# Will this change to a Trainium2 kernel pass its check?

The kernel runs 3 model parts in a row (qformer, siglip, santa) on the 8 cores of one Trainium2 chip. It is written with Tile and Bass and kept as a source tree under src/, which a build step joins into one file. The check builds it, runs it in the instruction-level simulator with the race detector on, and compares the outputs with a reference. The source before the change passes.

## The change

~~~diff
--- a/src/schedule.py
+++ b/src/schedule.py
@@ -111,13 +111,13 @@
         st.after(s.y.got[1])
         santa_load.cache(k, "v_past", t.v_nat, st)
         last(k, s, t)
-        st.after(t.h.all[1])
+        natural(k, "y1_rows", s.y1T, s.y1, 9, (6, 7))
+        santa.new_tokens(k, t)
+        k.x.gather_rows("y1", k.y1_all[:, :], s.y1[:], behind=t.h.all[1])
+        santa.queries_half(k, t)
+        st.after(t.q_got)
         for i in range(2):
             santa_load.half(k, st, "w_o", t.w_o, i)
-        santa.new_tokens(k, t)
-        santa.queries_half(k, t)
-        natural(k, "y1_rows", s.y1T, s.y1, 9, (6, 7))
-        k.x.gather_rows("y1", k.y1_all[:, :], s.y1[:], behind=t.q_got)
         santa.attention_half(k, t)
         store(k, k.outs[0], k.y0_all)
         store(k, k.outs[1], k.y1_all)
~~~

## Review

The change moves the y1 transposes ahead of the token work and the y1 gather between the token and the query work, and places the w_o loads behind t.q_got. This look at src/schedule.py asks what surrounds the changed lines and which helpers and semaphores they name.

~~~text
$ cat -n src/schedule.py | sed -n '60,135p'
60	    k = State(tc, ins, outs)
61	    m, st = k.memory, k.stream
62	    p, s, t = QformerPlan(m), SiglipPlan(m), SantaPlan(m)
63	    with tc.manual_schedule():
64	        halves = [*p.x, p.y, *s.x, s.y, t.h]
65	        names = ["k", "v", "mix0", "mix1", "y0", "s_mix", "y1", "t_res", "t_q", "t_mix", "t_y", *[n for h in halves for n in h.names()]]
66	        k.x = Exchanges(k, names, [*p.shared(), *s.shared(), *t.shared(), k.y0_all, k.y1_all])
67	        setup(k, p)
68	        qformer_load.first(k, p, st)
69	        qformer.self_half(k, p)
70	        st.after(p.mix_got[0])
71	        qformer_load.cross(k, p, st)
72	        qformer_load.later_vectors(k, k.stack3)
73	        more_vectors(k, "vectors3", k.nc.sync, k.stack3)
74	        qformer.first_out(k, p)
75	        extra = [*siglip_load.vectors(k, k.stack4), *santa_load.vectors(k, t, k.stack4)]
76	        more_vectors(k, "vectors4", k.nc.sync, k.stack4, extra)
77	        siglip_load.out_rest(k, st)
78	        qformer.cross_queries(k, p)
79	        st.after(p.v)
80	        qformer_load.late(k, p, st)
81	        santa_load.loads(k, t, st, ("w_k",))
82	        qformer.cross_half(k, p)
83	        st.after(p.mix_got[1])
84	        qformer_load.ffn_weights(k, p, st)
85	        qformer.second_out(k, p)
86	        st.after(p.x[1].all[1])
87	        siglip_load.loads(k, s, st)
88	        siglip_load.up_rest(k, s, st)
89	        qformer.ffn(k, p)
90	        pack(k, s)
91	        st.after(p.y.got[1])
92	        siglip_load.out_weights(k, s, st, slice(0, 4))
93	        siglip_load.down_rest(k, s, st)
94	        between(k, p, s)
95	        st.after(s.x[0].all[1])
96	        siglip_load.out_weights(k, s, st, slice(4, 8))
97	        siglip_load.up_weights(k, s, st)
98	        siglip.attention(k, s)
99	        natural(k, "y0_rows", p.y0T, p.y0, 6, (3,))
100	        st.after(s.mix_got)
101	        siglip_load.down_weights(k, s, st)
102	        santa_load.loads(k, t, st, ("w_v",))
103	        siglip.out(k, s)
104	        st.after(s.x[1].all[1])
105	        santa_load.cache(k, "k_past", t.k_nat, st)
106	        for i in range(2):
107	            santa_load.half(k, st, "w_q", t.w_q, i)
108	        k.x.gather_rows("y0", k.y0_all[:, :], p.y0[:], behind=s.x[1].all[1])
109	        siglip.ffn(k, s)
110	        santa.turn_keys(k, t)
111	        st.after(s.y.got[1])
112	        santa_load.cache(k, "v_past", t.v_nat, st)
113	        last(k, s, t)
114	        st.after(t.h.all[1])
115	        for i in range(2):
116	            santa_load.half(k, st, "w_o", t.w_o, i)
117	        santa.new_tokens(k, t)
118	        santa.queries_half(k, t)
119	        natural(k, "y1_rows", s.y1T, s.y1, 9, (6, 7))
120	        k.x.gather_rows("y1", k.y1_all[:, :], s.y1[:], behind=t.q_got)
121	        santa.attention_half(k, t)
122	        store(k, k.outs[0], k.y0_all)
123	        store(k, k.outs[1], k.y1_all)
124	        santa.out_half(k, t)
125	        santa.store(k, t, outs[2])
126	        k.x.close()
~~~

The schedule lines named t.q_got, t.h.all, s.y1 and w_o without defining them. This look asks which files across src/ define or use q_got, y1 and w_o, and which lines define gather_rows, natural and half.

~~~text
$ grep -rnE 'q_got|y1T|\by1\b|y1_rows|\bw_o\b|def gather_rows|def natural|def half|def after' src
src/schedule.py:56:        santa_residual.enter(k, sec, t, s.y1T, siglip.close(k, sec, s))
src/schedule.py:65:        names = ["k", "v", "mix0", "mix1", "y0", "s_mix", "y1", "t_res", "t_q", "t_mix", "t_y", *[n for h in halves for n in h.names()]]
src/schedule.py:116:            santa_load.half(k, st, "w_o", t.w_o, i)
src/schedule.py:119:        natural(k, "y1_rows", s.y1T, s.y1, 9, (6, 7))
src/schedule.py:120:        k.x.gather_rows("y1", k.y1_all[:, :], s.y1[:], behind=t.q_got)
src/common/rows_out.py:3:def natural(k, name, srcT, nat, n, banks):
src/common/stream.py:24:    def after(self, buffer):
src/common/exchange.py:19:    def gather_rows(self, name, got, given, behind):
src/qformer/layer.py:22:        ps, a = project(k, s, lambda c: p.w_o[:, c, :], lambda c: p.mix_got[0][:, c, :], 8, 6, 0)
src/qformer/plan.py:17:        self.w_o, self.w_co = (p(n, [128, 8, 768], BF) for n in ("w_o", "w_co"))
src/qformer/load.py:28:def half(k, st, name, pair, i, run=RUN):
src/qformer/load.py:37:    out_weights(k, "w_o", p.w_o, st)
src/santa/layer.py:6:        for view, value in ((p.q_got[:, 8:16, :], 0.0), (p.kT[:, 12 * 321 :], 0.0), (p.mix_all[:, 8:11, :], 0.0)):
src/santa/layer.py:21:    k.x.scatter("t_q", p.q_got[:, 0:8, :], p.q_give[:])
src/santa/layer.py:41:            ins = nc.tensor.matmul(ps, lhsT=mix[:, 0:128, h], rhs=p.w_o[h // 8][:, h % 8, :], start=False, stop=h == 15)
src/santa/plan.py:9:        self.w_q, self.w_o = ([p(f"t_{n}{i}", [128, 8, 256], BF) for i in range(2)] for n in ("w_q", "w_o"))
src/santa/plan.py:18:        self.q_give, self.q_got = p("t_q_give", [128, 8, 24], BF), p("t_q_got", [128, 16, 24], BF)
src/santa/plan.py:26:        return [self.res_got, *self.h.all, self.q_got, self.mix_all, self.y_all]
src/santa/attention.py:11:    q = lambda b, n: p.q_got[:].rearrange("p r (h b) -> p (r h) b", b=12)[:, 0:n, b]
src/santa/load.py:10:def half(k, st, name, pair, i, queue=None):
src/santa/residual.py:6:def enter(k, s, p, y1T, tokens):
src/santa/residual.py:13:    layer_norm(k, s, y1T[:, :, 0:12], [first], 9, 7, 12, EPS, lambda lo, hi: wide("t_g_a", 12, lo, hi), 1, CUTS, emit, fill)
src/santa/residual.py:23:        a = s.pool.did(nc.gpsimd.tensor_copy(give[:, i, to, :], y1T[:, src, 0:12]))
src/siglip/layer.py:19:        ps, a = project(k, s, lambda c: p.w_o[c // 4][:, c % 4, :] if c < 8 else p.w_o[1][:, 4, :], lambda c: p.mix_got[:, c, :], 9, 9, 0)
src/siglip/layer.py:38:        return s.dve.did(k.nc.vector.tensor_tensor(p.y1T[:, :, lo:hi], ps[:, :, lo:hi], p.xb[:, :, lo:hi], ALU.add))
src/siglip/plan.py:17:        self.w_o = [p("s_w_o0", [128, 4, 1152], BF), p("s_w_o1", [128, 5, 1152], BF)]
src/siglip/plan.py:19:        self.y1T = p("s_y1T", [128, 9, 32], BF)
src/siglip/plan.py:20:        self.y1 = p("s_y1", [32, 1152], BF)
src/siglip/load.py:23:    t = p.w_o[cores.start // 4]
~~~

The grep showed src/common/exchange.py with gather_rows at line 19. This look asks on which engine, queue and semaphores gather_rows and scatter work, and what behind= does.

~~~text
$ cat -n src/common/exchange.py | sed -n '1,26p'
1	ALL = [list(range(8))]
2	class Exchanges:
3	    def __init__(self, k, names, shared):
4	        self.k = k
5	        self.manager = k.tc.collective(replica_groups=ALL, shared_outs=[t[:] for t in shared], sems=len(names))
6	        self.c = self.manager.__enter__()
7	        self.sem = dict(zip(names, self.c.sems))
8	    def _send(self, name, got, given, **pattern):
9	        inc = self.c.remote_dma_broadcast_einops(got, given, remote_sem=self.sem[name], **pattern)
10	        self.c.wait_inc(self.sem[name], inc, acquire=[got])
11	    def scatter_heads(self, name, got, given, rest):
12	        inc = self.c.remote_dma_broadcast_einops(got[:, 0:8, :], given[:], remote_sem=self.sem[name], rearrange="R p S f -> S p R f")
13	        for h in range(2):
14	            out, src = got[64 * h : 64 * h + 64, 8, :], rest[32 * h : 32 * h + 8, :, :]
15	            inc += self.c.remote_dma_broadcast_einops(out, src, remote_sem=self.sem[name], rearrange="R p S f -> S (R p) f")
16	        self.c.wait_inc(self.sem[name], inc, acquire=[got[:]])
17	    def gather(self, name, got, given):
18	        self._send(name, got, given, repeat="R p f -> S p R f")
19	    def gather_rows(self, name, got, given, behind):
20	        gpsimd = self.k.nc.gpsimd
21	        gpsimd.keepalive_nop([gpsimd.lower_ap(behind[:])])
22	        self._send(name, got, given, repeat="R p f -> S (R p) f")
23	    def scatter(self, name, got, given):
24	        self._send(name, got, given, rearrange="R p S f -> S p R f")
25	    def close(self):
26	        self.manager.__exit__(None, None, None)
~~~

The grep placed after at src/common/stream.py line 24. This look asks what after() does to the loads that follow and which queue they are issued on.

~~~text
$ cat -n src/common/stream.py | sed -n '1,25p'
1	SLOTS = 8
2	RUN = 768
3	def chunks(n, run=RUN):
4	    parts = -(-n // run)
5	    cuts = [n * i // parts for i in range(parts + 1)]
6	    return [slice(a, b) for a, b in zip(cuts, cuts[1:])]
7	class Stream:
8	    def __init__(self, k):
9	        self.k, self.turn, self.gate = k, 0, None
10	        self.ring = [k.tc.alloc_semaphore(f"ring{i}") for i in range(SLOTS)]
11	    def take(self):
12	        self.turn += 1
13	        return self.ring[(self.turn - 1) % SLOTS]
14	    def load(self, tensor, *parts, reads=(), run=RUN, queue=None):
15	        sem, queue = self.take(), queue or self.k.nc.sync
16	        gate, self.gate = self.gate, None
17	        tensors = [t[:] for t in (tensor, gate, *reads) if t is not None]
18	        pieces = [(v[..., c], x[..., c]) for v, x in parts for c in chunks(v.shape[-1], run)]
19	        with self.k.tc.tile_critical(name=f"load{self.turn}", done={(sem, 16 * len(pieces)): tensors}):
20	            if gate is not None:
21	                queue.keepalive_nop([queue.lower_ap(gate[:])])
22	            for view, source in pieces:
23	                queue.dma_start(out=view, in_=source).then_inc(sem, 16)
24	    def after(self, buffer):
25	        self.gate = buffer
~~~

The grep placed natural at src/common/rows_out.py line 3. This look asks which engines and PSUM banks natural uses.

~~~text
$ cat -n src/common/rows_out.py | sed -n '1,14p'
1	from src.common.lines import Section
2	from src.common.turn import turn_back
3	def natural(k, name, srcT, nat, n, banks):
4	    with Section(k, name) as s:
5	        for i, b in enumerate(range(0, n, 8)):
6	            m = min(8, n - b)
7	            ps, ins = turn_back(k, [srcT[:, b + j, :] for j in range(m)], banks[i], 32)
8	            a = s.pe.did(ins)
9	            s.act.wait(a)
10	            s.act.did(k.nc.scalar.copy(nat[:, 128 * b : 128 * (b + m)], ps))
11	def store(k, out, rows):
12	    src = rows.rearrange("(r i) f -> r i f", i=32)
13	    k.nc.sync.dma_start(out=out[0:96, :].rearrange("(r i) f -> r i f", i=12), in_=src[:, 0:12, :])
14	    k.nc.sync.dma_start(out=out[96:256, :].rearrange("(r i) f -> r i f", i=20), in_=src[:, 12:32, :])
~~~

The grep showed the t_q scatter at src/santa/layer.py line 21. This look asks what new_tokens, queries_half, attention_half and out_half do, and in what order.

~~~text
$ cat -n src/santa/layer.py | sed -n '1,46p'
1	from src.common.lines import Section
2	from src.common.warm import warm
3	from src.santa import attention, keys, projections
4	def turn_keys(k, p):
5	    with Section(k, "t_keys") as s:
6	        for view, value in ((p.q_got[:, 8:16, :], 0.0), (p.kT[:, 12 * 321 :], 0.0), (p.mix_all[:, 8:11, :], 0.0)):
7	            s.pool.settle()
8	            s.pool.did(k.nc.gpsimd.memset(view, value))
9	        keys.turn(k, s, p, (3, 4, 5, 6))
10	def new_tokens(k, p):
11	    with Section(k, "t_key") as s:
12	        projections.new_token(k, s, p)
13	    k.stream.load(k.v_rows, (k.v_rows[:, :], p.v_new[:]), reads=[p.v_new])
14	    row = k.v_rows[:, :].unsqueeze(0)
15	    k.stream.load(p.v_nat, (p.v_nat[80:81, :, 3, :], row), reads=[k.v_rows])
16	def queries_half(k, p):
17	    with Section(k, "t_queries") as s:
18	        s.dve.touch(p.q_give[:, :, 0:12])
19	        s.act.touch(p.q_give[:, :, 12:24])
20	        projections.queries(k, s, p)
21	    k.x.scatter("t_q", p.q_got[:, 0:8, :], p.q_give[:])
22	def attention_half(k, p):
23	    with Section(k, "t_attention") as s:
24	        s.act.touch(p.pT, k.attn.recip)
25	        s.dve.touch(k.attn.maxes, p.diag, p.mix_give)
26	        attention.run(k, s, p)
27	        warm(k, 14)
28	    k.x.gather("t_mix", p.mix_all[:, 0:8, :], p.mix_give[:])
29	def out_half(k, p):
30	    nc, ones, ident = k.nc, k.consts.ones, k.consts.ident
31	    with Section(k, "t_out") as s:
32	        s.dve.touch(p.y)
33	        ps = k.arena.bank(0)[:, 0:256]
34	        nc.tensor.matmul(ps, lhsT=ones[0:1, :], rhs=p.rows[:, 128:384], start=True, stop=False)
35	        res = p.res_got[:].rearrange("p c (b i) -> p (c b) i", i=2)
36	        for i in range(2):
37	            nc.tensor.matmul(ps[0:96, 128 * i : 128 * i + 128], lhsT=res[:, :, i], rhs=ident[:], start=False, stop=False)
38	        warm(k, 6)
39	        mix = p.mix_all[:].rearrange("p c (b h) -> p (c b) h", h=16)
40	        for h in range(16):
41	            ins = nc.tensor.matmul(ps, lhsT=mix[:, 0:128, h], rhs=p.w_o[h // 8][:, h % 8, :], start=False, stop=h == 15)
42	        s.dve.wait(s.pe.did(ins))
43	        s.dve.did(nc.vector.tensor_copy(p.y[:], ps[0:96, :]))
44	    k.x.gather("t_y", p.y_all[:], p.y[:])
45	def store(k, p, out):
46	    k.nc.sync.dma_start(out=out.rearrange("b (s c) -> b s c", s=8), in_=p.y_all[:])
~~~

The exchange lines showed that gather_rows puts a keepalive_nop of behind on gpsimd before a remote broadcast into k.y1_all. This look at lines 1 to 59 of src/schedule.py asks where y1_all is placed and what last runs before the gather.

~~~text
$ cat -n src/schedule.py | sed -n '1,59p'
1	from src.common.arena import BF, Arena
2	from src.common.attend import Scratch
3	from src.common.consts import Consts
4	from src.common.exchange import Exchanges
5	from src.common.lines import Section
6	from src.common.norm import Norm
7	from src.common.rows_out import natural, store
8	from src.common.setup import more_vectors, setup
9	from src.common.stream import Stream
10	from src.common.warm import Warm
11	from src.common.vectors import Columns, Stack
12	from src.qformer import layer as qformer
13	from src.qformer import load as qformer_load
14	from src.qformer.plan import Plan as QformerPlan
15	from src.santa import layer as santa
16	from src.santa import load as santa_load
17	from src.santa import residual as santa_residual
18	from src.santa.plan import Plan as SantaPlan
19	from src.siglip import layer as siglip
20	from src.siglip import load as siglip_load
21	from src.siglip import residual as siglip_residual
22	from src.siglip.pack import pack
23	from src.siglip.plan import Plan as SiglipPlan
24	class Memory:
25	    def __init__(self, a):
26	        self.kept = a.region("kept", 25 * 1024)
27	        self.early = a.region("early", 42752)
28	        self.outs = a.region("outs", 24576)
29	        self.siglip = a.region("siglip", 29120)
30	        self.siglip_out = a.region("siglip_out", 20736)
31	        self.work = a.region("work", 62 * 1024)
32	        self.last = self.work.again(36 * 1024)
33	class State:
34	    def __init__(self, tc, ins, outs):
35	        self.tc, self.nc, self.ins, self.outs = tc, tc.nc, ins, outs
36	        self.arena = Arena(self.nc)
37	        self.memory = m = Memory(self.arena)
38	        put = m.kept.put
39	        self.sems = {n: tc.alloc_semaphore("line_" + n) for n in ("pe", "act", "dve", "pool")}
40	        self.consts, self.norm, self.attn = Consts(self, put), Norm(put), Scratch(put)
41	        self.stack, self.stack2, self.stack3, self.stack4 = (Stack(put, f"stack{i}", n) for i, n in enumerate((3, 19, 39, 100)))
42	        columns = Columns(self.stack, self.stack2, self.stack3, self.stack4)
43	        self.col, self.wide, self.cols, self.col16 = columns.col, columns.wide, columns.cols, columns.col16
44	        self.stream, self.warm = Stream(self), Warm(put, BF)
45	        self.y0_all = self.nc.dram_tensor("y0_all", [256, 768], BF)
46	        self.y1_all = self.nc.dram_tensor("y1_all", [256, 1152], BF)
47	        self.v_rows = self.nc.dram_tensor("v_rows", [12, 128], BF)
48	        self.w_rest = self.nc.dram_tensor("w_rest", [128, 1152], BF)
49	def between(k, p, s):
50	    with Section(k, "q_end") as sec:
51	        a = qformer.close(k, sec, p)
52	        siglip_residual.enter(k, sec, s, p.y0T, a)
53	    s.x[0].send(k)
54	def last(k, s, t):
55	    with Section(k, "s_end") as sec:
56	        santa_residual.enter(k, sec, t, s.y1T, siglip.close(k, sec, s))
57	    t.h.send(k)
58	    k.x.scatter("t_res", t.res_got[:], t.res_give[:].rearrange("p (s f) -> p s f", s=8))
59	def run(tc, ins, outs):
~~~

The Santa layer showed calls to projections.new_token and projections.queries. This look at src/santa/projections.py asks which engines and PSUM banks they use.

~~~text
$ cat -n src/santa/projections.py | sed -n '1,32p'
1	from concourse import mybir
2	from src.common.matmul import chain
3	from src.santa.keys import view
4	ALU = mybir.AluOpType
5	ACT = mybir.ActivationFunctionType
6	def new_token(k, s, p):
7	    nc, pe = k.nc, s.pe
8	    ps = k.arena.bank(2)[:, 0:12]
9	    a = pe.did(chain(nc, ps, [(p.w_k[:, j, :], p.h_own[:, j, :]) for j in range(16)]))
10	    s.dve.wait(a)
11	    s.dve.did(nc.vector.tensor_scalar(view(p)[:, :, 320], ps, k.col("t_b_k"), None, ALU.add))
12	    ps = k.arena.bank(3)[0:12, 0:128]
13	    chain(nc, ps, [(p.h_own[:, j, :], p.w_v[:, j, :]) for j in range(16)], stop=False)
14	    a = pe.did(nc.tensor.matmul(ps, lhsT=k.consts.ones[0:1, 0:12], rhs=p.rows[:, 0:128], start=False, stop=True))
15	    s.act.wait(a)
16	    s.act.did(nc.scalar.copy(p.v_new[:], ps))
17	    p.b_q.make(k, s, lambda j, i: p.w_q[j // 8][:, j % 8, 128 * i : 128 * i + 128], 16, "t_b_a", [(0, 2, 128, "t_b_q", 0)], 4)
18	def queries(k, s, p):
19	    nc = k.nc
20	    marks = []
21	    for h in range(2):
22	        ps = k.arena.bank(4 + h)[:, 0:96]
23	        a = s.pe.did(chain(nc, ps, [(p.w_q[j // 8][:, j % 8, 128 * h : 128 * h + 128], p.h.block(j)) for j in range(16)]))
24	        out, src = p.q_give[:, :, 12 * h : 12 * h + 12], ps.rearrange("p (c b) -> p c b", b=12)
25	        bias = p.b_q.col(h)
26	        if h:
27	            s.act.wait(a)
28	            marks.append(s.act.did(nc.scalar.activation(out, src, ACT.Identity, bias=bias)))
29	        else:
30	            s.dve.wait(a)
31	            marks.append(s.dve.did(nc.vector.tensor_scalar(out, src, bias, None, ALU.add)))
32	    s.hand(p.q_give, *marks)
~~~

The rows_out lines showed natural relying on Section, with an Act wait on the PE count. This look at src/common/lines.py asks what Section orders at its borders and how tiles are acquired and released.

~~~text
$ cat -n src/common/lines.py | sed -n '1,49p'
1	import re
2	class Line:
3	    def __init__(self, engine, sem):
4	        self.engine, self.sem, self.n = engine, sem, 0
5	    def did(self, ins):
6	        ins.then_inc(self.sem, 1)
7	        self.n += 1
8	        return self, self.n
9	    def wait(self, *marks):
10	        for line, n in marks:
11	            self.engine.wait_ge(line.sem, n)
12	    def touch(self, *places):
13	        for place in places:
14	            first = [slice(0, 1)] * (len(place.shape) - 1) + [slice(0, 2)]
15	            self.did(self.engine.memzero(place[tuple(first)]))
16	        self.settle()
17	    def settle(self):
18	        if self.n:
19	            self.engine.wait_ge(self.sem, self.n)
20	class Section:
21	    def __init__(self, k, name):
22	        self.k, self.name, self.done, self.handed = k, name, {}, set()
23	        nc = k.nc
24	        engines = {"pe": nc.tensor, "act": nc.scalar, "dve": nc.vector, "pool": nc.gpsimd}
25	        self.pe, self.act, self.dve, self.pool = (Line(e, k.sems[n]) for n, e in engines.items())
26	        self.lines = self.pe, self.act, self.dve, self.pool
27	    def hand(self, tensor, *marks):
28	        tensor = self.k.arena.psum[tensor] if isinstance(tensor, int) else tensor
29	        for line, n in marks:
30	            self.done.setdefault((line.sem, n), []).append(tensor[:])
31	        self.handed.add(tensor.name)
32	    def counted(self, sem, total, *tensors):
33	        self.done[(sem, total)] = [t[:] for t in tensors]
34	        self.handed.update(t.name for t in tensors)
35	    def __enter__(self):
36	        self.guard = self.k.tc.tile_critical(name=self.name, done=self.done)
37	        self.guard.__enter__()
38	        return self
39	    def __exit__(self, kind, value, trace):
40	        if kind is None:
41	            tensors = self.k.arena.tensors
42	            for line in self.lines:
43	                if not line.n:
44	                    continue
45	                body = " ".join(str(i) for i in self.k.nc.cur_bb.bb.instructions if str(i.engine) == str(line.engine.engine))
46	                named = dict.fromkeys(re.findall(r"sym_ap\(([^)]*)\)", body))
47	                rest = [tensors[n][:] for n in named if n in tensors and n not in self.handed]
48	                self.done.setdefault((line.sem, line.n), []).extend(rest)
49	        return self.guard.__exit__(kind, value, trace)
~~~

The grep showed the Santa residual reading s.y1T at lines 13 and 23 of src/santa/residual.py. This look asks which engines read y1T.

~~~text
$ cat -n src/santa/residual.py | sed -n '1,24p'
1	from concourse import mybir
2	from src.common.norm import layer_norm
3	from src.santa.config import EPS
4	from src.santa.plan import CUTS
5	ALU = mybir.AluOpType
6	def enter(k, s, p, y1T, tokens):
7	    nc, wide = k.nc, k.wide
8	    first = tokens(0, 12)
9	    def emit(lo, hi, scaled, rstd):
10	        give = p.h.give[p.h.part(lo)]
11	        s.hand(give, s.dve.did(nc.vector.tensor_tensor(give[:], scaled, rstd, ALU.mult)))
12	    fill = [lambda s: tokens(12, 32)]
13	    layer_norm(k, s, y1T[:, :, 0:12], [first], 9, 7, 12, EPS, lambda lo, hi: wide("t_g_a", 12, lo, hi), 1, CUTS, emit, fill)
14	    scaled, out = (t[:, 0:192].rearrange("p (j t) -> p j t", t=12) for t in (k.norm.out, k.norm.cen))
15	    rstd = k.norm.rstd[:, 0:12].unsqueeze(1).broadcast_to([128, 16, 12])
16	    s.dve.did(nc.vector.tensor_tensor(out, scaled, rstd, ALU.mult))
17	    s.dve.settle()
18	    s.dve.did(nc.vector.tensor_tensor(p.h_own[:], out, wide("t_b_a", 12), ALU.add))
19	    s.pool.wait(first)
20	    give = p.res_give[:].rearrange("p (s b i) -> p i s b", b=12, i=2)
21	    for i, to, src in ((0, slice(0, 5), slice(0, 9, 2)), (0, slice(5, 8), slice(1, 6, 2)), (1, slice(0, 4), slice(1, 8, 2)), (1, slice(4, 8), slice(0, 7, 2))):
22	        s.pool.settle()
23	        a = s.pool.did(nc.gpsimd.tensor_copy(give[:, i, to, :], y1T[:, src, 0:12]))
24	    s.hand(p.res_give, a)
~~~

Line 27 of lines.py lets a section mark a tensor finished at an earlier count, which drops it from the closing list. This look at src/siglip/layer.py asks whether close hands y1T or a bank too early.

~~~text
$ cat -n src/siglip/layer.py | sed -n '1,39p'
1	from concourse import mybir
2	from src.common.ffn import down, up
3	from src.common.lines import Section
4	from src.common.out_proj import project
5	from src.common.warm import warm
6	from src.siglip import attention as heads
7	from src.siglip import residual, rest
8	from src.siglip.config import FF_BLOCKS
9	ALU = mybir.AluOpType
10	def attention(k, p):
11	    with Section(k, "s_attention") as s:
12	        s.act.touch(p.qk[:, 1:2, :], p.v, k.attn.pT)
13	        s.dve.touch(p.qk[:, 0:1, :], k.attn.diag, k.attn.maxes, p.mix_give, p.ext_give)
14	        heads.run(k, s, p)
15	        warm(k, 14)
16	    k.x.scatter_heads("s_mix", p.mix_got, p.mix_give, p.ext_give)
17	def out(k, p):
18	    with Section(k, "s_out") as s:
19	        ps, a = project(k, s, lambda c: p.w_o[c // 4][:, c % 4, :] if c < 8 else p.w_o[1][:, 4, :], lambda c: p.mix_got[:, c, :], 9, 9, 0)
20	        residual.middle(k, s, p, ps, a)
21	        k.nc.scalar.preload_act_table_set("gelu_apprx_tanh_and_others")
22	    p.x[1].send(k)
23	    rest.run(k, p)
24	def ffn(k, p):
25	    with Section(k, "s_ffn") as s:
26	        marks = up(k, s, p.w_up, p.x[1], FF_BLOCKS, p.b_up.col, p.hid, range(4))
27	        down(k, s, p.w_down, p.hid, marks, p.y, 0, FF_BLOCKS, (4, 5, 6))
28	    p.y.send(k, 0)
29	    with Section(k, "s_down") as s:
30	        down(k, s, p.w_down, p.hid, [], p.y, 1, FF_BLOCKS, (1, 2))
31	        k.nc.scalar.preload_act_table_set("natural_log_exp_and_others")
32	        warm(k, 12)
33	    p.y.send(k, 1)
34	def close(k, s, p):
35	    ps, a = p.y.fold(k, s, 0)
36	    def tokens(lo, hi):
37	        s.dve.wait(a)
38	        return s.dve.did(k.nc.vector.tensor_tensor(p.y1T[:, :, lo:hi], ps[:, :, lo:hi], p.xb[:, :, lo:hi], ALU.add))
39	    return tokens
~~~

residual.py line 13 passes y1T to layer_norm inside s_end, and natural takes banks 6 and 7 next in the changed order. This look at src/common/norm.py asks which banks layer_norm uses and whether any tile is handed early.

~~~text
$ cat -n src/common/norm.py | sed -n '1,59p'
1	from concourse import mybir
2	from src.common.arena import BF, F32
3	from src.common.matmul import chain
4	ALU = mybir.AluOpType
5	ACT = mybir.ActivationFunctionType
6	class Norm:
7	    def __init__(self, put):
8	        self.cen, self.out, self.sq = put("n_cen", [128, 288], F32), put("n_out", [128, 288], F32), put("n_sq", [128, 288], BF)
9	        self.near, self.rstd = put("n_near", [128, 288], BF), put("n_rstd", [128, 32], F32)
10	def total(k, ps, xb, r):
11	    def make(view):
12	        out = r[:] if view is None else view
13	        ins = k.nc.vector.tensor_tensor(out, ps, xb[:], ALU.add)
14	        return (out, ins) if view is None else ins
15	    return make
16	def layer_norm(k, s, x, ready, own, twice, width, eps, gain, bank, cuts, emit, fill=()):
17	    nc, norm, ones = k.nc, k.norm, k.consts.ones
18	    pe, act, dve, pool = s.pe, s.act, s.dve, s.pool
19	    n = own + twice
20	    view = lambda t, m: t[:, 0 : m * width].rearrange("p (j t) -> p j t", t=width)
21	    over = lambda ap, m: ap.unsqueeze(1).broadcast_to([128, m, width])
22	    cen, sq, out, rstd = view(norm.cen, own), view(norm.sq, own), view(norm.out, n), norm.rstd[:, 0:width]
23	    mean, var = (k.arena.bank(b)[:, 0:width] for b in (bank, bank + 1))
24	    fill, near = list(fill), x
25	    if callable(x):
26	        near, total = view(norm.near, own), x
27	        dve.wait(*ready)
28	        pe.wait(dve.did(total(near)))
29	        x, a = total(None)
30	        dve.wait(dve.did(a))
31	    else:
32	        pe.wait(*ready)
33	    if fill:
34	        fill.pop(0)(s)
35	    a = pe.did(chain(nc, mean, [(ones[:], near[:, j, :]) for j in [*range(own), *range(twice)]]))
36	    dve.wait(a)
37	    centered = dve.did(nc.vector.scalar_tensor_tensor(cen, over(mean, own), -1.0 / (128 * n), x, ALU.mult, ALU.add))
38	    pool.wait(centered)
39	    g = pool.did(nc.gpsimd.tensor_tensor(out[:, 0:own, :], cen, gain(0, own), ALU.mult))
40	    if twice:
41	        pool.settle()
42	        g = pool.did(nc.gpsimd.tensor_tensor(out[:, own:n, :], cen[:, 0:twice, :], gain(own, n), ALU.mult))
43	    dve.settle()
44	    a = dve.did(nc.vector.tensor_tensor(sq, cen, cen, ALU.mult))
45	    if fill:
46	        fill.pop(0)(s)
47	    pe.wait(a)
48	    a = pe.did(chain(nc, var, [(ones[:], sq[:, j, :]) for j in [*range(own), *range(twice)]]))
49	    act.wait(a)
50	    a = act.did(nc.scalar.activation(rstd, var, ACT.Ln, scale=1.0 / (128 * n), bias=k.consts.eps(eps)))
51	    s.hand(bank, centered)
52	    s.hand(bank + 1, a)
53	    act.wait(a)
54	    a = act.did(nc.scalar.activation(rstd, rstd, ACT.Exp, scale=-0.5))
55	    if fill:
56	        fill.pop(0)(s)
57	    dve.wait(a, g)
58	    for lo, hi in zip(cuts, cuts[1:]):
59	        emit(lo, hi, out[:, lo:hi, :], over(rstd, hi - lo))
~~~

s_end uses banks 0, 1 and 2 (fold bank 0 at siglip/layer.py line 35, layer_norm bank 1 at residual.py line 13), and neither file hands y1T. No cycle or lost wait appeared in the lines read. Does the check of the changed kernel agree?

## Verdict

1. The change moves natural ahead of new_tokens and the y1 gather between new_tokens and queries_half, gates the gather on t.h.all[1] instead of t.q_got, and issues both w_o loads after queries_half behind t.q_got.
2. Gather target: y1_all is its own DRAM tensor (schedule.py 46), so an earlier arrival overwrites no SBUF tile. Its semaphore is the separate name y1 (line 65; exchange.py 7), and wait_inc acquires y1_all before the stores.
3. natural reads y1T, written by DVE at siglip/layer.py 38. Neither close nor residual.py hands y1T, so lines.py 42 to 48 list it at the final counts and PE waits for s_end.
4. Banks: s_end uses 0 (siglip/layer.py 35), 1 and 2 (residual.py 13, norm.py 23); natural uses 6 and 7; new_token and queries use 2 to 5. The full body of keys.turn on bank 6 was not read; it lies in an earlier section in both orders, so this is likely safe.
5. Sync queue: v_rows and v_nat now stand before w_o. The q_got gate needs t_q from the peers, sent behind y1, which needs h.all[1], already sent in last. The t_y send waits for w_o (santa/layer.py 41 to 44), but it stands after the t_q send, which does not, so no cycle.
6. The heaviest risk is the order of the sends and the sync queue in step 5; it comes out clear.

Forecast: passes.

## The check

~~~text
tile_stack_qformer_siglip_santa.py: 45 modules, 1517 lines
Relative error of output 0 in the simulator: 3.476e-03
Relative error of output 1 in the simulator: 4.519e-03
Relative error of output 2 in the simulator: 5.263e-03
1 passed
~~~

## What the pass rests on

The check passed with all three outputs inside tolerance, but a pass does not show why. The gather now follows natural with new_tokens and the gate on t.h.all[1] in between, so its safety likely rests on s.y1 being listed at the last Act count of y1_rows. Does the check fail if s.y1 is listed at the first Act count?

The closing list of y1_rows (lines.py 42 to 48) marks s.y1 finished at the last Act count. natural makes two copies for n = 9: columns 0 to 1023, then 1024 to 1151. The patch hands s.y1 at the first count, so the Pool broadcast behind t.h.all[1] may read the second part while Act still writes it. y0_rows has one copy (n = 6) and keeps its true count. Without the last count the send should race with the second copy.

~~~diff
--- a/src/common/rows_out.py
+++ b/src/common/rows_out.py
@@ -7,7 +7,9 @@
             ps, ins = turn_back(k, [srcT[:, b + j, :] for j in range(m)], banks[i], 32)
             a = s.pe.did(ins)
             s.act.wait(a)
-            s.act.did(k.nc.scalar.copy(nat[:, 128 * b : 128 * (b + m)], ps))
+            mark = s.act.did(k.nc.scalar.copy(nat[:, 128 * b : 128 * (b + m)], ps))
+            if b == 0:
+                s.hand(nat, mark)
 def store(k, out, rows):
     src = rows.rearrange("(r i) f -> r i f", i=32)
     k.nc.sync.dma_start(out=out[0:96, :].rearrange("(r i) f -> r i f", i=12), in_=src[:, 0:12, :])
~~~

Data race: the race detector likely raises RaceCondition on s_y1 between the second Act copy of natural and the remote broadcast read of the y1 gather; the build itself likely succeeds.

~~~text
tile_stack_qformer_siglip_santa.py: 45 modules, 1519 lines
E   concourse.bass_interp.WorkerRaceCondition: Worker process crashed during simulation: 1 (exit code 1), 2 (exit code 1), 3 (exit code 1), 4 (exit code 1), 5 (exit code 1), 6 (exit code 1), 7 (exit code 1), 8 (exit code 1)
E   Worker 1 raised bass_rust.RaceCondition: Single-core race (core 0)
E   READ(timed_kernel/s_y1_180) without proper synchronization with prior op WRITE(timed_kernel/s_y1_180) which is Activation instruction #91, but this READ is only synchronized with Activation instructions through #90.
E   Prior Instruction I-2343 : ACT TensorCopy wait:S[line_pe]>=120 out=[dt.bfloat16@timed_kernel/s_y1_180_set+1024:[[1152, 32], [1, 128]]] in=[dt.bfloat16@bank7_set:[[1024, 32], [1, 128]]]  update:S[line_act]++1 layer=timed_kernel
E   Current Instruction I-2432 :  PL RemoteDMABroadcastHostgenTriggerAnt wait:S[line_act]>=82 out=[dt.bfloat16@y1_all_set:[[1, 1], [1, 294912]]] in=[dt.bfloat16@timed_kernel/s_y1_180_set:[[1152, 32], [1, 1152]]] contiguous_bytes=2304 remote_sem=119 remote_sem_name=collective_6_88 local_sem_update=SyncUpdate(sync_type='semaphore', id=138, ant_name='DMAHOSTGEN0_88', update_mode='sem-add-imm', update_value=16, update_reg=None) src_stride_d=0 src_stride_i=262144 src_stride_j=0 dst_stride_s=73728 dst_stride_i=2304 dst_stride_j=0 dim_i=32 dim_j=1 dst_shared=False cce=0 cce_dtype=0 replica_group_size=8 port_peer_only=False  layer=timed_kernel
E   Prior WRITE AP: PhysicalAccessPattern(ap=[[1152, 32], [1, 128]], offset=1024, dtype=dt.bfloat16, dynamic_ap_info=None, memref='timed_kernel/s_y1_180', memsetref='timed_kernel/s_y1_180_set', shape_register=None, bass_ap=None)
E   Current READ AP: PhysicalAccessPattern(ap=[[1152, 32], [1, 1152]], offset=0, dtype=dt.bfloat16, dynamic_ap_info=None, memref='timed_kernel/s_y1_180', memsetref='timed_kernel/s_y1_180_set', shape_register=None, bass_ap=None)
E   Shadow view of prior WRITE:1690
E   Shadow view of current READ:1748
E   Prior Instruction Traceback:
E     File "test_sim_stack_qformer_siglip_santa.py", line 1161, in test_tile_stack_qformer_siglip_santa
E       _rtest()
E     File "test_sim_stack_qformer_siglip_santa.py", line 867, in test_tile_stack_qformer_siglip_santa
E       _ret = tile_stack_qformer_siglip_santa_kernel(tc, ins, outs)
E     File "src/main.py:12, in tile_stack_qformer_siglip_santa_kernel
E       schedule__run(tc, ins, outs)
E     File "src/schedule.py:114, in schedule__run
E       common_rows_out__natural(k, "y1_rows", s.y1T, s.y1, 9, (6, 7))
E     File "src/common/rows_out.py:10, in common_rows_out__natural
E       mark = s.act.did(k.nc.scalar.copy(nat[:, 128 * b : 128 * (b + m)], ps))
E   Current Instruction Traceback:
E     File "test_sim_stack_qformer_siglip_santa.py", line 1161, in test_tile_stack_qformer_siglip_santa
E       _rtest()
E     File "test_sim_stack_qformer_siglip_santa.py", line 867, in test_tile_stack_qformer_siglip_santa
E       _ret = tile_stack_qformer_siglip_santa_kernel(tc, ins, outs)
E     File "src/main.py:12, in tile_stack_qformer_siglip_santa_kernel
E       schedule__run(tc, ins, outs)
E     File "src/schedule.py:116, in schedule__run
E       k.x.gather_rows("y1", k.y1_all[:, :], s.y1[:], behind=t.h.all[1])
E     File "src/common/exchange.py:22, in gather_rows
E       self._send(name, got, given, repeat="R p f -> S (R p) f")
E     File "src/common/exchange.py:9, in _send
E       inc = self.c.remote_dma_broadcast_einops(got, given, remote_sem=self.sem[name], **pattern)
E     File "concourse/tile.py", line 989, in remote_dma_broadcast_einops
E     File "concourse/bass.py", line 830, in remote_dma_broadcast_einops
E   caused by RuntimeError: in instruction I-2432: OpDebugInfo(OpDebugInfoData { op_name: None, tensorizer_id: None, filename: Some("tile_stack_qformer_siglip_santa.py"), lineno: Some(192), bass_funcname: Some("common_exchange__Exchanges._send"), kernel_name: Some("test_tile_stack_qformer_siglip_santa:timed_kernel"), 
E   (The other workers' errors are in this exception's `raised`, and on stderr.)
1 failed
~~~

## Why

In src/common/rows_out.py, natural fills s.y1 with two Act copies, and the section y1_rows lists s.y1 at its last line_act count. The changed kernel, whose y1 gather follows natural and new_tokens behind t.h.all[1], passed. With s.y1 handed at the first count, the Pool broadcast waited for line_act 82, and the race detector raised RaceCondition between the second copy, columns 1024 to 1151, and the broadcast's read of s.y1. That run isolates the listed count of s.y1; the gate on t.h.all[1] and the w_o loads behind t.q_got were not tested separately. With s.y1 listed at the count of its last copy, the gather held both behind t.q_got before the change and behind t.h.all[1] after it; listed at the first copy, it raced in the changed order.

Read before the verdict: src/schedule.py:60-135, src/common/exchange.py:1-26, src/common/stream.py:1-25, src/common/rows_out.py:1-14, src/santa/layer.py:1-46, src/schedule.py:1-59, src/santa/projections.py:1-32, src/common/lines.py:1-49, src/santa/residual.py:1-24, src/siglip/layer.py:1-39, src/common/norm.py:1-59.
